# Will this change to a Trainium2 kernel pass its check?

The kernel runs 4 model parts in a row (deberta, fastc, griffin, zamba) on the 8 cores of one Trainium2 chip. It is written with Tile and Bass and kept as a source tree under src/, which a build step joins into one file. The check builds it, runs it in the instruction-level simulator with the race detector on, and compares the outputs with a reference. The source before the change passes.

## The change

~~~diff
--- a/src/common/norms.py
+++ b/src/common/norms.py
@@ -5,15 +5,11 @@
 WARM_BANK, WARM = 3, 9
 def spans(first, last):
     return [Span("ln_stats", 24 * 3, first, last, copies=2), Span("ln_mv", 8, first, last, copies=2), Span("ln_rstd", 4, first, last, copies=2)]
-def rstd_of(k, var, n, eps, scale=1.0, on_act=True):
-    nc, r = k.nc, k.sb("ln_rstd", [128, 1], F32)
-    if on_act:
-        nc.scalar.activation(out=r[:n], in_=var, func=ROOT, bias=k[f"eps{eps}"][:n], scale=scale)
-    else:
-        nc.vector.tensor_scalar(out=r[:n], in0=var, scalar1=scale, scalar2=eps, op0=ALU.mult, op1=ALU.add)
-        nc.gpsimd.tensor_tensor(out=r[:n], in0=r[:n], in1=k["neghalf"][:n], op=ALU.pow)
+def rstd_of(k, var, n, eps, scale=1.0):
+    r = k.sb("ln_rstd", [128, 1], F32)
+    k.nc.scalar.activation(out=r[:n], in_=var, func=ROOT, bias=k[f"eps{eps}"][:n], scale=scale)
     return r[:n]
-def layer_stats(k, x, eps, parts=(), add=None, dummies=WARM, jobs=0, on_act=True):
+def layer_stats(k, x, eps, parts=(), add=None, dummies=WARM, jobs=0):
     k.idle(jobs, True)
     warm.keep(k, WARM_BANK, dummies)
     n, width = x.shape
@@ -25,7 +21,7 @@
         for at in range(lo, hi, CHUNK):
             k.nc.vector.bn_stats(out=st[:n, at // CHUNK, :], in_=x[:, at : at + CHUNK])
     k.nc.vector.bn_aggr(out=mv[:n], in_=st[:n].rearrange("p a b -> p (a b)"))
-    return mv[:n, 0:1], rstd_of(k, mv[:n, 1:2], n, eps, on_act=on_act)
+    return mv[:n, 0:1], rstd_of(k, mv[:n, 1:2], n, eps)
 def normalize(k, out, x, mean, rstd):
     k.nc.vector.tensor_scalar(out=out, in0=x, scalar1=mean, scalar2=rstd, op0=ALU.subtract, op1=ALU.mult)
 def affine(k, out, between, x, mean, rstd, gain, bias):
--- a/src/deberta/attention.py
+++ b/src/deberta/attention.py
@@ -33,6 +33,5 @@
     k.stream.advance("d.out", k["d_mixr1"][0:1, 0, 0:16])
     for name in GAINS:
         vectors.spread(k, "d_" + name, k["d_" + name], D, (2, 3))
-        warm.keep(k, 1, 4)
-    warm.keep(k, 1, 4)
+        warm.keep(k, 1, 2)
 
--- a/src/fastc/attention.py
+++ b/src/fastc/attention.py
@@ -1,5 +1,5 @@
 from src.common import softmax, warm
-from src.common.kit import AF, ALU, BF, F32
+from src.common.kit import AF, ALU, BF, F32, ROOT
 from src.fastc import qkv
 from src.fastc.config import EDGE, OWN, RUN, WIN
 HALF = 384
@@ -36,6 +36,10 @@
     softmax.Section(k, [unit(i) for i in range(6)], jobs, banks).run("f_attention", PLAN, tiles)
     k.window.post("mix", out[:, 1:9].rearrange("p s t -> p (s t)"), rearrange="R (a b) (S t) -> S (R b) a t", sizes={"b": RUN})
     k.stream.advance("f.out", k["f_mixr"][0:1, 0, 0:16])
-    k.table(AF.Sigmoid)
-    warm.keep(k, 3, 14)
+    nc.gpsimd.tensor_copy(out=k.sb("tick", [1, 16])[:], in_=k["f_mixr"][0:1, 0, 0:16])
+    k.window.deliver(k["y0"][:])
+    for name in ("g_yu", "g_ri"):
+        k.stream.start_aside(name)
+    k.table(ROOT)
+    warm.keep(k, 3, 9)
 
--- a/src/fastc/conv.py
+++ b/src/fastc/conv.py
@@ -1,14 +1,13 @@
 from src.common import norms
 from src.common.arena import Banks
-from src.common.kit import AF, ALU, F32
+from src.common.kit import AF, ALU, F32, ROOT
 from src.common.matmul import accumulate, narrow, pieces, wide
 from src.fastc.config import D, EDGE, EPS, KD, OWN, TAPS, WIN
 def gated(k):
     nc, cols, w = k.nc, k["f_cols_"], k.stream.get("f_pw1")
     n, hT = k.sb("f_n", [WIN, D]), k.sb("f_hT", [128, KD, WIN])
-    mean, rstd = norms.layer_stats(k, k["f_x2"][:], EPS, dummies=12, on_act=False)
-    k.window.deliver(k["y0"][:])
-    k.stream.start_aside("g_yu")
+    mean, rstd = norms.layer_stats(k, k["f_x2"][:], EPS, dummies=12)
+    k.table(AF.Sigmoid)
     norms.normalize(k, n[:], k["f_x2"][:], mean, rstd)
     norms.turn_affine(k, Banks(k, [4, 5]), n[:], hT, lambda f: cols.at("g_c", f), lambda f: cols.at("b_c", f), order=k["f_perm"][:])
     sig, uT = k.sb("f_sig", [128, KD, WIN], F32), k.sb("f_uT", [128, KD, WIN])
@@ -29,11 +28,13 @@
 def run(k):
     nc, cols = k.nc, k["f_cols_"]
     uT = gated(k)
+    k.table(ROOT)
     ps = k.ps(0, [128, D], F32)
     for f in range(KD):
         accumulate(nc, ps[:OWN, f * 128 : (f + 1) * 128], [(uT[:, f, j : j + OWN], k["f_diag"][:, j, f, :]) for j in range(TAPS)])
     n, sT = k.sb("f_n", [OWN, D]), k.sb("f_sT", [128, KD, OWN])
-    mean, rstd = norms.layer_stats(k, ps[:OWN], EPS, on_act=False)
+    mean, rstd = norms.layer_stats(k, ps[:OWN], EPS)
+    k.table(AF.Silu)
     banks = Banks(k, [4, 5])
     for lo in range(0, KD, 2):
         def silu(_, turned, lo=lo):
@@ -43,6 +44,7 @@
         part = slice(lo * 128, (lo + 2) * 128)
         norms.normalize(k, n[:, part], ps[:OWN, part], mean, rstd)
         norms.turn(k, banks, n[:, part], 2, silu)
+    k.table(ROOT)
     w = k.stream.get("f_pw2")
     parts = pieces(k, (1,), OWN, D)
     narrow(k, parts, lambda f: sT[:, f, :], lambda f: w[:, f, :], KD, (k["f_bpw2"],))
--- a/src/fastc/ffn.py
+++ b/src/fastc/ffn.py
@@ -4,10 +4,10 @@
 from src.common.matmul import pieces
 from src.common.mlp import CHUNK, Block, feed_forward
 from src.fastc.config import D, EPS, KD, KF, OWN
-def block(k, i, x, row, out, between, meanwhile, jobs=0, dummies=0, on_act=True):
+def block(k, i, x, row, out, between, meanwhile, jobs=0, dummies=0):
     nc, cols = k.nc, k["f_cols_"]
     n, hT, hid = k.sb("f_n", [OWN, D]), k.sb("f_hT", [128, KD, OWN]), k.sb(f"f_hid{i}", [128, KF, OWN])
-    mean, rstd = norms.layer_stats(k, x, EPS, dummies=dummies, jobs=jobs, on_act=on_act)
+    mean, rstd = norms.layer_stats(k, x, EPS, dummies=dummies, jobs=jobs)
     norms.normalize(k, n[:], x, mean, rstd)
     norms.turn_affine(k, Banks(k, [4, 5]), n[:], hT, lambda f: cols.at(f"g_f{i}", f), lambda f: cols.at(f"b_f{i}", f))
     k.table(AF.Silu)
@@ -21,5 +21,5 @@
 def first(k, between, meanwhile):
     block(k, 1, k["y0"][:, :D], k["f_bf1"], k.sb("f_x1", [128, D], F32)[:OWN], between, meanwhile, dummies=7)
 def second(k, between):
-    block(k, 2, k["f_x3"][:], k["f_bf2"], k.sb("f_x4", [OWN, D], F32)[:], between, lambda: k.stream.start_aside("g_ri"), jobs=4, on_act=False)
+    block(k, 2, k["f_x3"][:], k["f_bf2"], k.sb("f_x4", [OWN, D], F32)[:], between, lambda: None, jobs=1, dummies=6)
 
--- a/src/fastc/qkv.py
+++ b/src/fastc/qkv.py
@@ -6,7 +6,7 @@
 from src.common.stream import Bundle
 from src.fastc.config import D, EDGE, EPS, HD, KD, OWN, RUN, TOKENS, WIN
 HALF = TOKENS // 2
-WAIT = 40
+WAIT = 24
 def expect(k, root):
     k.t["f_edges"] = every = [k.nc.dram_tensor(f"f_edges{i}", [8 * EDGE, D], F32)[:, :] for i in range(2)]
     k.open(root, hall=k.sb("f_hall", [128, KD // 2, 2 * TOKENS])[:], first=every[0], last=every[1], mix=k.sb("f_mixr", [128, HD // RUN, WIN])[:])
--- a/src/fastc/tail.py
+++ b/src/fastc/tail.py
@@ -3,7 +3,7 @@
 from src.fastc.config import D, EPS, OWN
 def run(k):
     x4 = k["f_x4"]
-    mean, rstd = norms.layer_stats(k, x4[:], EPS, dummies=2, jobs=5)
+    mean, rstd = norms.layer_stats(k, x4[:], EPS, dummies=4, jobs=2)
     n, y1 = k.sb("f_n5", [OWN, D], F32), k.sb("y1", [OWN, D])
     norms.affine(k, y1[:], n[:], x4[:], mean, rstd, k["f_gout"][:], k["f_bout"][:])
 
--- a/src/griffin/mlp.py
+++ b/src/griffin/mlp.py
@@ -21,7 +21,7 @@
         k.nc.scalar.activation(out=gl[:], in_=t[:], func=AF.Gelu_apprx_tanh)
     def unit(self, m):
         self.k.nc.vector.tensor_tensor(out=self.hid[:, m, :], in0=self.ps[m, 1][:], in1=self.gl[m][:], op=ALU.mult)
-    def gated(self, first, second=lambda: None):
+    def gated(self, first=lambda: None, second=lambda: None, third=lambda: None):
         self.product(0, 1)
         self.gate(0)
         self.product(1, 0)
@@ -31,9 +31,10 @@
         self.gate(1)
         self.product(2, 0)
         self.unit(1)
+        second()
         self.product(2, 1)
+        third()
         self.gate(2)
-        second()
         self.unit(2)
     def down(self):
         k, w, hid, part = self.k, self.k.stream.get("g_down"), self.hid, self.k.sb("g_part", [128, KD, HALF])
--- a/src/griffin/plan.py
+++ b/src/griffin/plan.py
@@ -53,6 +53,6 @@
         Load("g_yu", [128, KD, 2 * CH], lambda: channels("w_y", "w_u"), "f.out", "f.ffn2", aside=True),
         whole("g_gate", [128, KD, HID], tiles("w_mgate"), "f.out", "g.end"), whole("g_up", [128, KD, HID], tiles("w_mup"), "f.out", "g.end"),
         whole("g_down", [128, MH, D], tiles("w_mdown"), "f.out", "z.in"), whole("g_wo", [128, KR, 128], tiles("w_o"), "f.out", "g.mlp"),
-        Load("g_ri", [128, KR, 2 * CH], lambda: channels("w_r", "w_i"), "f.conv", "g.gate", aside=True),
+        Load("g_ri", [128, KR, 2 * CH], lambda: channels("w_r", "w_i"), "f.out", "g.gate", aside=True),
     ]
 
--- a/src/griffin/recurrent.py
+++ b/src/griffin/recurrent.py
@@ -45,6 +45,6 @@
         ts = k.sb("g_ts", [128, HALF])
         dve.tensor_tensor(out=ts[:n], in0=trail[i][:n], in1=sides[i][:n], op=ALU.mult)
         sends.append(lambda post=post, ts=ts: post(k, "t", half, ts))
-    k.t["g_trails"], k.t["g_made"] = trail, [keep[0][:], keep[1][:EXT], thi[0][:], trail[0][:], trail[1][:EXT]]
+    k.t["g_trails"], k.t["g_made"] = trail, [keep[0][:], keep[1][:EXT], thi[0][:], trail[0][:]]
     return sends
 
--- a/src/schedule.py
+++ b/src/schedule.py
@@ -81,12 +81,12 @@
     g_inproj.gather(k)
     g_inproj.prepare(k)
     z_inputs.build_rest(k)
-    k.idle(12, True)
+    k.idle(8, True)
     g_inproj.residual(k)
     parts = [g_inproj.project(k, half) for half in range(2)]
     k.window.deliver(k["y1"][:])
     export.store(k, 1, k["y1_root"])
-    k.idle(4)
+    k.idle(3)
     g_channels.expect(k, **z_inproj.destinations(k))
     k.table(AF.Exp)
     sums = [g_recurrent.gates(k, half, banks) for half, banks in enumerate(((0, 1, 2), (3, 6, 7)))]
@@ -99,7 +99,7 @@
     g_output.send_squares(k, 0, g_output.project(k, 0))
     for send in sends[1]:
         send()
-    warm.keep(k, 4, 16)
+    k.idle(7)
     k.t["g_hiddens"] = hiddens = [g_mlp.Hidden(k, half, banks) for banks in [Banks(k, [0, 1, 2, 3])] for half in range(2)]
     hiddens[0].product(0, 0)
     hiddens[0].norm()
@@ -112,13 +112,16 @@
 def zamba(k):
     y2, y3 = [export.columns(k, 2, 2, 128, half) for half in range(2)], [export.tile(k, "y3_all", 256) for _ in range(2)]
     last = k["g_hiddens"][1]
+    squares = []
+    def block():
+        g_mlp.finish(k, 0)
+        squares.append(z_inproj.gather(k))
     last.product(0, 0)
-    last.gated(lambda: None)
+    last.gated(second=block, third=lambda: z_inproj.send_squares(k, squares[0]))
     k.table(ROOT)
     z_inproj.prepare(k)
-    g_mlp.finish(k, 0)
-    z_inproj.gather(k)
     last.down()
+    k.idle(len(k.jobs))
     def behind(i):
         if i == 0:
             z_ssd.split_run(k)
--- a/src/zamba/inproj.py
+++ b/src/zamba/inproj.py
@@ -9,7 +9,9 @@
 def gather(k):
     own = k["y2T"][:, :TOKENS]
     k.window.post("z_h", own, repeat="R p t -> S p R t")
-    k.window.post("z_ss", rms.add_squares(k, "z", 7, rms.squares(k, "z", own, True))[:], repeat="R p t -> S (R p) t")
+    return rms.squares(k, "z", own, True)
+def send_squares(k, sq):
+    k.window.post("z_ss", rms.add_squares(k, "z", 7, sq)[:], repeat="R p t -> S (R p) t")
 def residual(k):
     k.nc.gpsimd.tensor_copy(out=k.sb("z_x", [128, 2, TOKENS])[:], in_=k["z_h"][:, ds((k.rank("gpsimd") % 4) * 2, 2), :])
 def product(k, bank, at, n):
--- a/src/zamba/plan.py
+++ b/src/zamba/plan.py
@@ -8,7 +8,7 @@
 def spans():
     s = Span
     out = [
-        s("z_h", KB * ROW, "g.proj", "z.ssd"), s("z_ss8", 2 * ROW, "g.proj", "z.proj"), s("z_x", 2 * ROW, "z.proj", "z.out"), s("z_wf", KB * COLS * 2, "f.ffn2", "z.ssd"), s("z_gains", 2 * KB * 256, "f.qkv", "g.out"),
+        s("z_h", KB * ROW, "g.proj", "z.ssd"), s("z_ss8", 2 * ROW, "g.proj", "z.proj"), s("z_x", 2 * ROW, "z.proj", "z.out"), s("z_wf", KB * COLS * 2, "f.ffn2", "z.ssd"), s("z_gains", 2 * KB * 256, "f.qkv", "z.in"),
         s("z_diag", TAPS * TILES * 256, "g.in", "z.conv"), s("z_mask", 256, "d.end", "z.ssd"), s("z_sel", HEADS * 256, "d.end", "z.ssd"), s("z_run3", ROW, "d.end", "z.ssd"), s("z_dskip", HEADS * 256, "g.in", "z.ssd"), s("z_one", 4 * TOKENS, "d.end", "z.ssd"),
         s("z_negA", 4, "f.qkv", "z.ssd"), s("z_skip", 4 * HEADS, "g.in"), s("z_dtw", 2 * KB * HEADS * 2, "d.mlp", "z.in"), s("z_skip16", 2 * HEADS, "d.out", "g.in"),
         s("z_gz", 2 * HEADS * ROW, "z.conv", "z.ssd"), s("z_gzo", 2 * HEADS * ROW, "z.conv", "z.ssd"), s("z_t", 2 * ROW, "z.conv", copies=3), s("z_th", 2 * ROW, "z.conv", copies=3), s("z_ct", 2 * ROW, "z.proj", "z.conv", copies=3), s("z_rest", 2 * ROW, "z.proj", "z.conv"), s("z_mid", ROW, "z.proj", "z.conv"), s("z_u", TILES * (TOKENS + PAD + 1) * 2, "z.in", "z.conv"),
@@ -34,8 +34,8 @@
     pg = [((every, every, slice(i * STATE, (i + 1) * STATE)), u[:, :, ds(group + INNER + 2 * i * STATE, STATE)]) for i in range(2)]
     out = [
         Load("z_v", [128, 2 * KB, CH], [((every,) * 3, u[:, :, ds(k.rank("sync") * CH, CH)])], "f.qkv", "g.in"),
-        Load("z_z", [128, 2 * KB, CH], [((every,) * 3, z)], "f.out", "g.out"),
-        Load("z_pg", [128, 2 * KB, 2 * STATE], pg, "f.qkv", "g.in"),
+        Load("z_z", [128, 2 * KB, CH], [((every,) * 3, z)], "f.out", "z.in"),
+        Load("z_pg", [128, 2 * KB, 2 * STATE], pg, "f.qkv", "g.mlp"),
     ]
     return out + [Load("z_wo", [128, HEADS, D], [((every,) * 3, tiles("w_o"))], "z.proj", "z.out")]
 
~~~

## Review

The change moves loads, delivers, activation tables and spans across several files. This look asks in which order schedule.py runs the phases.

~~~text
$ cat -n src/schedule.py | sed -n '1,80p'
1	from contextlib import ExitStack
2	from src.common import consts, export, mlp, warm
3	from src.common.arena import Arena, Banks
4	from src.common.counts import CountSets
5	from src.common.kit import AF, ROOT, Kit
6	from src.common.stream import Stream
7	from src.deberta import attention as d_attention
8	from src.deberta import inputs as d_inputs
9	from src.deberta import mlp as d_mlp
10	from src.deberta import output as d_output
11	from src.deberta import plan as d_plan
12	from src.deberta import qkv as d_qkv
13	from src.deberta.config import STAGES as D_STAGES
14	from src.fastc import attention as f_attention
15	from src.fastc import conv as f_conv
16	from src.fastc import ffn as f_ffn
17	from src.fastc import inputs as f_inputs
18	from src.fastc import output as f_output
19	from src.fastc import plan as f_plan
20	from src.fastc import qkv as f_qkv
21	from src.fastc import tail as f_tail
22	from src.fastc.config import STAGES as F_STAGES
23	from src.griffin import channels as g_channels
24	from src.griffin import inproj as g_inproj
25	from src.griffin import inputs as g_inputs
26	from src.griffin import mlp as g_mlp
27	from src.griffin import output as g_output
28	from src.griffin import plan as g_plan
29	from src.griffin import recurrent as g_recurrent
30	from src.griffin.config import STAGES as G_STAGES
31	from src.zamba import inproj as z_inproj
32	from src.zamba import inputs as z_inputs
33	from src.zamba import output as z_output
34	from src.zamba import plan as z_plan
35	from src.zamba import ssd as z_ssd
36	from src.zamba.config import STAGES as Z_STAGES
37	STAGES = D_STAGES + F_STAGES + G_STAGES + Z_STAGES
38	def load_inputs(k):
39	    d_inputs.load(k)
40	    f_inputs.load(k)
41	def load_later_inputs(k):
42	    g_inputs.load(k)
43	    z_inputs.load(k)
44	def build_griffin(k):
45	    k["g_cols_"].build(k, 4)
46	    g_inputs.build(k)
47	    k.table(ROOT)
48	def build_zamba(k):
49	    k["z_cols_"].build(k, 6)
50	    z_inputs.build(k)
51	def deberta(k):
52	    d_inputs.turn_x(k)
53	    d_qkv.first(k)
54	    d_attention.run(k)
55	    k.rank("scalar")
56	    k.table(ROOT)
57	    f_inputs.patterns(k)
58	    f_inputs.spread_tables(k)
59	    z_inputs.load_steps(k)
60	    load_later_inputs(k)
61	    d_output.run(k)
62	    return d_mlp.run(k, lambda: f_inputs.build(k), lambda: f_inputs.turn(k))
63	def fastc(k, rest):
64	    y0 = export.rows(k, 0, 96, 768)
65	    f_qkv.expect(k, y0)
66	    def behind_norm():
67	        rest()
68	        z_inputs.patterns(k)
69	    f_ffn.first(k, lambda: build_griffin(k), behind_norm)
70	    f_qkv.run(k, lambda: build_zamba(k))
71	    f_attention.run(k)
72	    f_output.run(k)
73	    f_conv.run(k)
74	    export.store(k, 0, y0)
75	    z_inputs.fold_weights(k)
76	    k.t["y1_root"] = y1 = export.rows(k, 1, 96, 512)
77	    g_inproj.expect(k, y1)
78	    f_ffn.second(k, lambda: (g_inputs.fold_weights(k), k.table(ROOT)))
79	    f_tail.run(k)
80	def griffin(k):
~~~

Lines 81 to 160 of src/schedule.py come next. This look asks how the Griffin and Zamba parts call gated, gather and idle.

~~~text
$ cat -n src/schedule.py | sed -n '81,160p'
81	    g_inproj.gather(k)
82	    g_inproj.prepare(k)
83	    z_inputs.build_rest(k)
84	    k.idle(12, True)
85	    g_inproj.residual(k)
86	    parts = [g_inproj.project(k, half) for half in range(2)]
87	    k.window.deliver(k["y1"][:])
88	    export.store(k, 1, k["y1_root"])
89	    k.idle(4)
90	    g_channels.expect(k, **z_inproj.destinations(k))
91	    k.table(AF.Exp)
92	    sums = [g_recurrent.gates(k, half, banks) for half, banks in enumerate(((0, 1, 2), (3, 6, 7)))]
93	    sends = [g_recurrent.scan(k, half, sums[half], *parts[half]) for half in range(1)]
94	    for send in sends[0]:
95	        send()
96	    sends.append(g_recurrent.scan(k, 1, sums[1], *parts[1]))
97	    k.table(ROOT)
98	    warm.follow(k, 3, k["g_made"])
99	    g_output.send_squares(k, 0, g_output.project(k, 0))
100	    for send in sends[1]:
101	        send()
102	    warm.keep(k, 4, 16)
103	    k.t["g_hiddens"] = hiddens = [g_mlp.Hidden(k, half, banks) for banks in [Banks(k, [0, 1, 2, 3])] for half in range(2)]
104	    hiddens[0].product(0, 0)
105	    hiddens[0].norm()
106	    squares = []
107	    hiddens[0].gated(lambda: squares.append(g_output.project(k, 1)))
108	    g_output.send_squares(k, 1, squares[0])
109	    k.table(ROOT)
110	    hiddens[0].down()
111	    hiddens[1].norm()
112	def zamba(k):
113	    y2, y3 = [export.columns(k, 2, 2, 128, half) for half in range(2)], [export.tile(k, "y3_all", 256) for _ in range(2)]
114	    last = k["g_hiddens"][1]
115	    last.product(0, 0)
116	    last.gated(lambda: None)
117	    k.table(ROOT)
118	    z_inproj.prepare(k)
119	    g_mlp.finish(k, 0)
120	    z_inproj.gather(k)
121	    last.down()
122	    def behind(i):
123	        if i == 0:
124	            z_ssd.split_run(k)
125	            z_inproj.residual(k)
126	            k.stream.advance("z.proj", k["z_h"][0:1, 0, 0:16])
127	        if i == 3:
128	            z_output.expect(k, *y2, *y3)
129	            z_ssd.token_columns(k)
130	            k.window.deliver(g_mlp.rows(k, 0)[:])
131	            export.store(k, 2, y2[0])
132	    z_inproj.project(k, behind)
133	    z_ssd.scaled_values(k)
134	    z_ssd.products(k)
135	    z_ssd.spreads(k)
136	    z_ssd.fades(k)
137	    def link(h):
138	        if h < 2:
139	            z_ssd.links(k, *((0, 1), (1, 3))[h])
140	    z_inproj.gates(k, link)
141	    mixes = [z_ssd.mix(k, t) for t in range(2)]
142	    g_mlp.finish(k, 1)
143	    squares = [z_ssd.squares(k, t, ps) for t, (ps, _) in enumerate(mixes)]
144	    z_output.project(k, 0, mixes[0][1])
145	    for t in range(2):
146	        z_output.send_squares(k, t, squares[t])
147	    k.window.deliver(g_mlp.rows(k, 1)[:], 1)
148	    export.store(k, 2, y2[1], 256)
149	    k.table(ROOT)
150	    z_output.project(k, 1, mixes[1][1])
151	    z_output.residual_rows(k)
152	    warm.keep(k, 4, 6)
153	    for t in range(2):
154	        k.window.deliver(z_output.finish(k, t)[:], 2 + t)
155	        export.store(k, 3, y3[t], 128 * t)
156	    k.window.close()
157	def run(tc, ins, outs):
158	    k = Kit(tc, ins, outs)
159	    with ExitStack() as stack:
160	        spans = consts.spans(STAGES[0], STAGES[-1]) + warm.spans(STAGES[0], STAGES[-1]) + mlp.spans("d.mlp", "f.ffn2") + d_plan.spans() + f_plan.spans() + g_plan.spans() + z_plan.spans()
~~~

src/schedule.py imports Arena from src/common/arena.py. This look asks how Span stages decide byte placement.

~~~text
$ cat -n src/common/arena.py | sed -n '1,65p'
1	import random
2	from concourse import bass
3	SBUF_BYTES = 192 * 1024
4	BANK_BYTES = 2048
5	BANKS = 8
6	ALIGN = 32
7	TRIES = 400
8	class Span:
9	    def __init__(self, name, nbytes, first, last=None, copies=1):
10	        self.name, self.first, self.last, self.copies = name, first, last or first, copies
11	        self.nbytes = -(-nbytes // ALIGN) * ALIGN
12	def lay_out(spans, stages):
13	    at = {s: i for i, s in enumerate(stages)}
14	    named = {}
15	    for s in spans:
16	        one = named.setdefault(s.name, (s.nbytes, s.copies, []))
17	        assert one[:2] == (s.nbytes, s.copies) and at[s.first] <= at[s.last], s.name
18	        one[2].append((at[s.first], at[s.last]))
19	    def size(item):
20	        return item[1][0] * item[1][1]
21	    def life(item):
22	        return sum(b - a + 1 for a, b in item[1][2])
23	    seed = random.Random(1)
24	    for _ in range(TRIES):
25	        by_size, by_life, noise = seed.uniform(0.5, 2.5), seed.uniform(0, 3), seed.uniform(0, 1)
26	        order = sorted(named.items(), key=lambda x: -(size(x) ** by_size) * life(x) ** by_life * seed.uniform(1 - noise / 2, 1 + noise))
27	        plan, peak = place(order)
28	        if peak <= SBUF_BYTES:
29	            return plan
30	    use = [sum(size(item) for item in named.items() if any(a <= i <= b for a, b in item[1][2])) // 1024 for i in range(len(stages))]
31	    raise AssertionError(f"no plan fits: KB used by stage are {dict(zip(stages, use))}")
32	def place(items):
33	    placed, plan = [], {}
34	    for name, (nbytes, copies, lives) in items:
35	        size = nbytes * copies
36	        busy = sorted((o, o + n) for o, n, other in placed if any(x <= b and a <= y for a, b in lives for x, y in other))
37	        off = 0
38	        for lo, hi in busy:
39	            if off + size <= lo:
40	                break
41	            off = max(off, hi)
42	        placed.append((off, size, lives))
43	        plan[name] = (off, nbytes, copies)
44	    return plan, max(o + n for o, n, _ in placed)
45	class Arena:
46	    def __init__(self, tc, stack, spans, stages):
47	        self.plan = lay_out(spans, stages)
48	        self.turn = {}
49	        self.sbuf = stack.enter_context(tc.tile_pool(name="arena", bufs=1))
50	        self.psum = stack.enter_context(tc.tile_pool(name="banks", bufs=1, space=bass.MemoryType.PSUM))
51	    def sb(self, name, shape, dtype):
52	        off, nbytes, copies = self.plan[name]
53	        i = self.turn.get(name, 0)
54	        self.turn[name] = i + 1
55	        return self.sbuf.tile(shape, dtype, name=f"{name}_{i}", tag=f"{name}_{i}", offset=off + nbytes * (i % copies))
56	    def ps(self, bank, shape, dtype):
57	        i = self.turn["bank"] = self.turn.get("bank", 0) + 1
58	        return self.psum.tile(shape, dtype, name=f"ps{i}", tag=f"ps{i}", offset=bank * BANK_BYTES)
59	class Banks:
60	    def __init__(self, kit, banks, width=1):
61	        self.kit, self.banks, self.width, self.i = kit, banks, width, 0
62	    def take(self, shape, dtype):
63	        bank = self.banks[self.i % len(self.banks)]
64	        self.i += 1
65	        return self.kit.ps(bank, shape, dtype)
~~~

The function place in arena.py lets names share bytes when their stage ranges are disjoint. A hazard is a tile used outside its range, such as w_z_z, w_z_pg, z_gains or w_g_ri. This look asks which ranges the Zamba plan sets for z_gains, z_wf and the weights, before the change.

~~~text
$ cat -n src/zamba/plan.py | sed -n '1,40p'
1	from src.common import rms
2	from src.common.arena import Span
3	from src.common.columns import Columns, row, rows_of
4	from src.common.kit import ds
5	from src.common.stream import Load
6	from src.zamba.config import CH, COLS, D, HEADS, INNER, KB, PAD, STATE, TAPS, TILES, TOKENS
7	ROW = TOKENS * 2
8	def spans():
9	    s = Span
10	    out = [
11	        s("z_h", KB * ROW, "g.proj", "z.ssd"), s("z_ss8", 2 * ROW, "g.proj", "z.proj"), s("z_x", 2 * ROW, "z.proj", "z.out"), s("z_wf", KB * COLS * 2, "f.ffn2", "z.ssd"), s("z_gains", 2 * KB * 256, "f.qkv", "g.out"),
12	        s("z_diag", TAPS * TILES * 256, "g.in", "z.conv"), s("z_mask", 256, "d.end", "z.ssd"), s("z_sel", HEADS * 256, "d.end", "z.ssd"), s("z_run3", ROW, "d.end", "z.ssd"), s("z_dskip", HEADS * 256, "g.in", "z.ssd"), s("z_one", 4 * TOKENS, "d.end", "z.ssd"),
13	        s("z_negA", 4, "f.qkv", "z.ssd"), s("z_skip", 4 * HEADS, "g.in"), s("z_dtw", 2 * KB * HEADS * 2, "d.mlp", "z.in"), s("z_skip16", 2 * HEADS, "d.out", "g.in"),
14	        s("z_gz", 2 * HEADS * ROW, "z.conv", "z.ssd"), s("z_gzo", 2 * HEADS * ROW, "z.conv", "z.ssd"), s("z_t", 2 * ROW, "z.conv", copies=3), s("z_th", 2 * ROW, "z.conv", copies=3), s("z_ct", 2 * ROW, "z.proj", "z.conv", copies=3), s("z_rest", 2 * ROW, "z.proj", "z.conv"), s("z_mid", ROW, "z.proj", "z.conv"), s("z_u", TILES * (TOKENS + PAD + 1) * 2, "z.in", "z.conv"),
15	        s("z_uc", TILES * ROW, "z.proj", "z.ssd"), s("z_dt", 2 * ROW, "z.proj", "z.ssd", copies=4), s("z_run", 64, "z.proj", "z.ssd"),
16	        s("z_G", 384 * 2, "z.conv", "z.ssd"), s("z_fade", HEADS * 384 * 2, "z.conv", "z.ssd"), s("z_link", HEADS * 384 * 2, "z.conv", "z.ssd"),
17	        s("z_vd", 2 * HEADS * 256, "z.conv", "z.ssd"), s("z_mg", HEADS * 512, "z.ssd", copies=2), s("z_mo", HEADS * 256, "z.ssd", "z.out", copies=2),
18	        s("z_part", 4 * ROW, "z.out", copies=4), s("z_got", 4 * ROW, "z.proj", "z.end", copies=4), s("z_xrows", 2 * ROW, "z.ssd", "z.end"), s("y3", ROW, "z.out", "z.end", copies=2), s("y3_all", 2 * D, "g.end", "z.end", copies=2), s("zo_ss8", ROW, "z.proj", "z.end", copies=2),
19	    ]
20	    out += Columns.spans("z_cols", 16 + TAPS * TILES + HEADS + 2, "d.out", "f.qkv", "z.end")
21	    return out + rms.spans("z", TOKENS, "g.end", "z.ssd") + rms.spans("zo", TOKENS // 2, "z.ssd", "z.end", wide=HEADS, sums=2)
22	def columns(k, engine):
23	    def v(name):
24	        return k.ins["zamba_" + name]
25	    group = (k.rank(engine) // 4) * STATE
26	    at = [k.rank(engine) * CH + i * 128 for i in range(HEADS)] + [group + INNER, group + INNER + 2 * STATE]
27	    entries = [("g_a", rows_of(v("g_a")))] + [(f"taps{i}", [(0, v("taps")[:, ds(c, 128)])]) for i, c in enumerate(at)]
28	    return Columns("z_cols", entries + [("g_o", rows_of(v("g_o"))), ("dt_bias", row(v("dt_bias"))), ("a_log", row(v("a_log")))])
29	def loads(k):
30	    every = slice(None)
31	    def tiles(name):
32	        return k.ins["zamba_" + name].rearrange("(k p) n -> p k n", p=128)
33	    z, u, group = tiles("w_z"), tiles("w_u"), (k.rank("sync") // 4) * STATE
34	    pg = [((every, every, slice(i * STATE, (i + 1) * STATE)), u[:, :, ds(group + INNER + 2 * i * STATE, STATE)]) for i in range(2)]
35	    out = [
36	        Load("z_v", [128, 2 * KB, CH], [((every,) * 3, u[:, :, ds(k.rank("sync") * CH, CH)])], "f.qkv", "g.in"),
37	        Load("z_z", [128, 2 * KB, CH], [((every,) * 3, z)], "f.out", "g.out"),
38	        Load("z_pg", [128, 2 * KB, 2 * STATE], pg, "f.qkv", "g.in"),
39	    ]
40	    return out + [Load("z_wo", [128, HEADS, D], [((every,) * 3, tiles("w_o"))], "z.proj", "z.out")]
~~~

The schedule calls gated with block and send_squares at new positions. This look asks which PSUM banks Hidden takes and what g_mlp.finish uses, for a clash with product, gate and unit.

~~~text
$ cat -n src/griffin/mlp.py | sed -n '1,55p'
1	from src.common import pipeline, rms
2	from src.common.kit import AF, ALU, BF, F32
3	from src.common.matmul import accumulate, add_up
4	from src.common.pipeline import Product
5	from src.griffin.config import D, EPS, HALF, KD, MH, TOKENS
6	N_BANK = 7
7	class Hidden:
8	    def __init__(self, k, half, banks):
9	        self.k, self.half, self.banks, self.ps, self.gl = k, half, banks, {}, {}
10	        self.hid = k.sb("g_hid", [128, MH, HALF])
11	    def product(self, m, up):
12	        k, w = self.k, self.k.stream.get("g_up" if up else "g_gate")
13	        ps = self.ps[m, up] = self.banks.take([128, HALF], F32)
14	        accumulate(k.nc, ps[:], [(w[:, f, m * 128 : (m + 1) * 128], k[f"g_hall{self.half}"][:, f, :]) for f in range(KD)])
15	    def norm(self):
16	        self.rb = self.k.t[f"g_rb{self.half}"] = rms.inverse(self.k, "g", N_BANK, self.k[f"g_ss{self.half}"], D, EPS)
17	    def gate(self, m):
18	        k, t = self.k, self.k.sb("g_t", [128, HALF], F32)
19	        gl = self.gl[m] = k.sb("g_gl", [128, HALF], F32)
20	        k.nc.vector.tensor_tensor(out=t[:], in0=self.ps[m, 0][:], in1=self.rb[:], op=ALU.mult)
21	        k.nc.scalar.activation(out=gl[:], in_=t[:], func=AF.Gelu_apprx_tanh)
22	    def unit(self, m):
23	        self.k.nc.vector.tensor_tensor(out=self.hid[:, m, :], in0=self.ps[m, 1][:], in1=self.gl[m][:], op=ALU.mult)
24	    def gated(self, first, second=lambda: None):
25	        self.product(0, 1)
26	        self.gate(0)
27	        self.product(1, 0)
28	        first()
29	        self.unit(0)
30	        self.product(1, 1)
31	        self.gate(1)
32	        self.product(2, 0)
33	        self.unit(1)
34	        self.product(2, 1)
35	        self.gate(2)
36	        second()
37	        self.unit(2)
38	    def down(self):
39	        k, w, hid, part = self.k, self.k.stream.get("g_down"), self.hid, self.k.sb("g_part", [128, KD, HALF])
40	        products = [Product([(w[:, m, f * 128 : (f + 1) * 128], hid[:, m, :]) for m in range(MH)], part[:, f, :]) for f in range(KD)]
41	        pipeline.run(k, f"g_down{self.half}", products, (4, 5, 6, 7), [w, hid, part], HALF)
42	        k.window.post(f"got{self.half}", part[:], rearrange="R p S t -> S p R t")
43	def finish(k, half):
44	    here = slice(half * HALF, (half + 1) * HALF)
45	    y2T = k["y2T"] if half else k.sb("y2T", [128, TOKENS])
46	    ps, y = k.ps(3 + half, [128, HALF], F32), k.sb("g_y", [128, HALF], F32)
47	    add_up(k, ps[:], k[f"g_got{half}"])
48	    k.nc.vector.tensor_tensor(out=y[:], in0=ps[:], in1=k[f"g_rb{half}"][:], op=ALU.mult)
49	    k.nc.vector.tensor_tensor(out=y2T[:, here], in0=y[:], in1=k["g_x1"][:, here], op=ALU.add)
50	def rows(k, half):
51	    ps, out = k.ps(6, [128, 2, 128], BF), k.sb("g_rows", [128, 2, 128])
52	    for a in range(2):
53	        k.nc.tensor.transpose(ps[:, a, :], k["y2T"][:, half * HALF + a * 128 : half * HALF + (a + 1) * 128], k["ident"][:])
54	    k.nc.vector.tensor_copy(out=out[:], in_=ps[:])
55	    return out
~~~

The plan shows w_z_v ending at g.in, while w_z_pg, w_z_z and z_gains get later ends. Hazards: deferred jobs reading w_z_v after g.in, SBUF fit, bank 3 and 7 reuse, Pool order around y0. This look asks what each deferred job reads.

~~~text
$ cat -n src/zamba/inputs.py | sed -n '1,50p'
1	from src.common.fold import gains, jobs, narrow_job
2	from src.common.kit import AF, ALU, F32
3	from src.common.taps import diagonals
4	from src.common.stream import Bundle
5	from src.zamba.config import CH, COLS, HEADS, KB, STATE, TAPS, TILES, TOKENS
6	from src.zamba.plan import columns
7	from src.zamba.ssd import ROWS
8	FAR = -1.0e30
9	def load(k):
10	    k.t["z_cols_"] = cols = columns(k, "gpsimd")
11	    small = Bundle(k, "z_small", k.nc.gpsimd)
12	    cols.load(k, small)
13	    small.dma_start(out=k.sb("z_skip16", [128, HEADS])[:], in_=k.ins["zamba_skip"].partition_broadcast(128))
14	    small.start()
15	def load_steps(k):
16	    tiny = Bundle(k, "z_tiny", k.nc.gpsimd)
17	    tiny.dma_start(out=k.sb("z_dtw", [128, 2 * KB, HEADS])[:], in_=k.ins["zamba_w_dt"].rearrange("(k p) n -> p k n", p=128))
18	    tiny.start()
19	def patterns(k):
20	    nc = k.nc
21	    mask = k.sb("z_mask", [128, 128])
22	    nc.gpsimd.memset(mask[:], 0.0)
23	    nc.gpsimd.affine_select(out=mask[:], in_=mask[:], pattern=[[1, 128]], compare_op=ALU.is_ge, fill=FAR, base=0, channel_multiplier=-1)
24	    sel = k.sb("z_sel", [ROWS, HEADS, 128])
25	    nc.gpsimd.memset(sel[:], 0.0)
26	    for q in range(0, ROWS, 32):
27	        nc.gpsimd.tensor_copy(out=sel[q : q + HEADS], in_=k["ident"][:HEADS, :HEADS].unsqueeze(2).broadcast_to([HEADS, HEADS, 128]))
28	    nc.gpsimd.memset(k.sb("z_run3", [ROWS, TOKENS])[:], 0.0)
29	    nc.gpsimd.memset(k.sb("z_one", [HEADS, TOKENS], F32)[:], 1.0)
30	def build(k):
31	    cols = k["z_cols_"]
32	    gains(k, "z_gains", 2 * KB, lambda i: cols.at("g_a", i))
33	    neg = k.sb("z_negA", [HEADS, 1], F32)
34	    k.nc.scalar.activation(out=neg[:], in_=cols.at("a_log"), func=AF.Exp)
35	    k.nc.vector.tensor_scalar(out=neg[:], in0=neg[:], scalar1=-1.0, scalar2=None, op0=ALU.mult)
36	def build_rest(k):
37	    nc, cols = k.nc, k["z_cols_"]
38	    nc.vector.tensor_copy(out=k.sb("z_skip", [128, HEADS], F32)[:], in_=k["z_skip16"][:])
39	    diagonals(k, k.sb("z_dskip", [128, HEADS, 128])[:], 128, lambda h: k["z_skip"][:, h : h + 1])
40	    diag = k.sb("z_diag", [128, TILES, TAPS, 128])
41	    for i in range(TILES):
42	        diagonals(k, diag[:, i], 128, lambda j: cols.at(f"taps{i}", j), 0.5)
43	def fold_weights(k):
44	    wf = k.sb("z_wf", [128, KB, COLS])
45	    def part(at, n):
46	        return wf[:, :, at : at + n]
47	    k.later(*jobs(k, part(CH, CH), lambda: k.stream.get("z_v"), "z_gains", KB))
48	    k.later(*jobs(k, part(2 * CH, 2 * STATE), lambda: k.stream.get("z_pg"), "z_gains", KB))
49	    k.later(narrow_job(k, part(2 * CH + 2 * STATE, HEADS), lambda: k["z_dtw"], "z_gains", KB))
50	    k.later(*jobs(k, part(0, CH), lambda: k.stream.get("z_z"), "z_gains", KB))
~~~

The number of jobs and their order decide which stage each runs in, because idle pops a fixed count. This look asks how fold.py splits a weight into jobs and which operands and engines they use.

~~~text
$ cat -n src/common/fold.py | sed -n '1,29p'
1	from src.common.kit import BF, F32
2	from src.common.taps import diagonals
3	BANKS = (4, 5)
4	def gains(k, name, n, col):
5	    diag = k.sb(name, [128, n, 128], BF)
6	    diagonals(k, diag[:], 128, col)
7	def jobs(k, out, raw, diag, n_k):
8	    def one(kt, act_only=False):
9	        w, n = raw(), out.shape[2]
10	        ps = k.ps(BANKS[kt % 2], [128, 512], F32)
11	        for i, part in enumerate((kt, n_k + kt)):
12	            k.nc.tensor.matmul(ps[:, :n], lhsT=k[diag][:, part, :], rhs=w[:, part, :], start=i == 0, stop=i == 1)
13	        if kt % 2 or act_only:
14	            k.nc.scalar.copy(out=out[:, kt, :], in_=ps[:, :n])
15	        else:
16	            k.nc.vector.tensor_copy(out=out[:, kt, :], in_=ps[:, :n])
17	    return [lambda act_only=False, kt=kt: one(kt, act_only) for kt in range(n_k)]
18	def narrow_job(k, out, raw, diag, n_k):
19	    def all_tiles(act_only=False):
20	        w, n = raw(), out.shape[2]
21	        ps = k.ps(BANKS[0], [128, n_k, n], F32)
22	        for kt in range(n_k):
23	            for i, part in enumerate((kt, n_k + kt)):
24	                k.nc.tensor.matmul(ps[:, kt, :], lhsT=k[diag][:, part, :], rhs=w[:, part, :], start=i == 0, stop=i == 1)
25	        if act_only:
26	            k.nc.scalar.copy(out=out, in_=ps[:])
27	        else:
28	            k.nc.vector.tensor_copy(out=out, in_=ps[:])
29	    return all_tiles
~~~

The Zamba size KB fixes the number of fold jobs. This look asks for the constants and the stage list in the Zamba config file.

~~~text
$ grep -rnE '^[A-Z, ]+ = |STAGES' src/zamba/config.py
1:TOKENS, D, BLOCK, INNER, STATE = 256, 2048, 1024, 4096, 128
2:HEADS, HD = 4, 128
3:CH = HEADS * HD
4:KB = BLOCK // 128
5:TILES = HEADS + 2
6:COLS = 2 * CH + 2 * STATE + HEADS
7:FT = D // 128
8:TAPS, PAD = 4, 3
9:EPS = 1e-5
10:STAGES = ["z.in", "z.proj", "z.conv", "z.ssd", "z.out", "z.end"]
11:ALL = ("core_a", "core_b", "hbm")
12:SPEC = {"zamba_w_z": (None, ALL), "zamba_w_dt": (None, ALL), "zamba_w_o": (ALL, None)}
~~~

The jobs count is settled: 8 for z_v, 8 for z_pg, 1 for z_dtw, 8 for z_z; the first 11 cover z_v before project. In the change k.idle(3) and k.idle(7) pop ten more, and the last four run right after last.down, which uses banks 4 to 7 through the pipeline helper. This look asks how pipeline.run allocates, waits on and releases those banks.

~~~text
$ cat -n src/common/pipeline.py | sed -n '1,22p'
1	from src.common.kit import F32
2	class Product:
3	    def __init__(self, pairs, out):
4	        self.pairs, self.out = pairs, out
5	def run(k, name, products, banks, tiles, n):
6	    nc, counts = k.nc, k.counts.take()
7	    ps = [k.ps(bank, [128, n], F32) for bank in banks]
8	    left, done = [], {}
9	    with k.tc.tile_critical(name=name, done=done):
10	        for i, p in enumerate(products):
11	            slot, engine = ps[i % len(ps)], ("dve", "act")[i % 2]
12	            if i >= len(ps):
13	                counts.wait("pe", left[i - len(ps)])
14	            last = len(p.pairs) - 1
15	            for j, (lhsT, rhs) in enumerate(p.pairs):
16	                dst = slot[:] if len(rhs.shape) == 2 else slot[:].rearrange("p (a b) -> p a b", a=rhs.shape[1])
17	                inst = nc.tensor.matmul(dst, lhsT=lhsT, rhs=rhs, start=j == 0, stop=j == last)
18	            counts.wait(engine, counts.tick("pe", inst))
19	            src = slot[:] if len(p.out.shape) == 2 else slot[:].rearrange("p (a b) -> p a b", a=p.out.shape[1])
20	            inst = nc.scalar.copy(out=p.out, in_=src) if engine == "act" else nc.vector.tensor_copy(out=p.out, in_=src)
21	            left.append(counts.tick(engine, inst))
22	        done.update(counts.done([*tiles, *ps]))
~~~

The split of gather puts product(2, 1) between rms.squares and rms.add_squares. This look asks how many copies that tile has and which bank and engine are used.

~~~text
$ cat -n src/common/rms.py | sed -n '1,32p'
1	from src.common.arena import Span
2	from src.common.kit import AF, ALU, BF, F32, ROOT
3	def spans(prefix, n, first, last, factors=1, wide=1, sums=1):
4	    return [Span(f"{prefix}_sq", 2 * n * wide, first, last, copies=2), Span(f"{prefix}_ss", 4 * n, first, last, copies=sums),
5	            Span(f"{prefix}_rms", 4 * n // 128, first, last, copies=sums), Span(f"{prefix}_rb", 4 * n, first, last, copies=factors)]
6	def squares(k, prefix, tile, on_dve=False):
7	    sq = k.sb(f"{prefix}_sq", list(tile.shape), BF)
8	    if on_dve:
9	        k.nc.vector.tensor_tensor(out=sq[:], in0=tile, in1=tile, op=ALU.mult)
10	    else:
11	        k.nc.scalar.activation(out=sq[:], in_=tile, func=AF.Square)
12	    return sq
13	def add_squares(k, prefix, bank, sq):
14	    n, pieces = sq.shape[-1], [sq[:]] if len(sq.shape) == 2 else [sq[:, i, :] for i in range(sq.shape[1])]
15	    ps, row = k.ps(bank, [128, n], F32), k.sb(f"{prefix}_ss", [1, n], F32)
16	    for i, piece in enumerate(pieces):
17	        k.nc.tensor.matmul(ps[:1], lhsT=k["ones"][:, 0:1], rhs=piece, start=i == 0, stop=i == len(pieces) - 1)
18	    k.nc.vector.tensor_copy(out=row[:], in_=ps[:1])
19	    return row
20	def factors(k, prefix, bank, every, count, eps):
21	    tiles = every.shape[1] // 128
22	    ps, r = k.ps(bank, [128, tiles], F32), k.sb(f"{prefix}_rms", [128, tiles], F32)
23	    for t in range(tiles):
24	        k.nc.tensor.matmul(ps[:, t : t + 1], lhsT=every[:, t * 128 : (t + 1) * 128], rhs=k["ones8"][:, 0:1], start=True, stop=True)
25	    k.nc.scalar.activation(out=r[:], in_=ps[:], func=ROOT, bias=k[f"eps{eps}"][:], scale=1.0 / count)
26	    return r
27	def inverse(k, prefix, bank, every, count, eps):
28	    n = every.shape[1]
29	    ps, rb = k.ps(bank, [128, n], F32), k.sb(f"{prefix}_rb", [128, n], F32)
30	    k.nc.tensor.matmul(ps[:], lhsT=k["ones8"][:], rhs=every[:], start=True, stop=True)
31	    k.nc.scalar.activation(out=rb[:], in_=ps[:], func=ROOT, bias=k[f"eps{eps}"][:], scale=1.0 / count)
32	    return rb
~~~

rms takes bank 7 for add_squares and keeps two squares tiles; hidden 1 draws bank 3 for (0,1) and (2,1), with finish(0) between them after unit(0). This look asks whether any caller still passes on_act, and who reads g_made, WAIT and y0.

~~~text
$ grep -rnE 'on_act|g_made|WAIT|"y0"|gated\(|rstd_of|start_aside|\.gather\(|g_trails' src
src/griffin/inproj.py:18:    rstd = norms.rstd_of(k, ss[:OWN, 0:1], OWN, EPS, 1.0 / BLOCK)
src/griffin/mlp.py:24:    def gated(self, first, second=lambda: None):
src/griffin/recurrent.py:42:        start = k["g_trails"][i][:n, HALF - 1 :] if half else 0.0
src/griffin/recurrent.py:48:    k.t["g_trails"], k.t["g_made"] = trail, [keep[0][:], keep[1][:EXT], thi[0][:], trail[0][:], trail[1][:EXT]]
src/deberta/mlp.py:15:    y, n, y0 = k.sb("d_y2", [OWN, D], F32), k.sb("d_n2", [OWN, D], F32), k.sb("y0", [OWN, D])
src/deberta/plan.py:19:        Span("d_y2", D * 4, "d.end", "f.ffn1"), Span("d_n2", D * 4, "d.end", "f.ffn1"), Span("y0", D * 2, "d.end", "f.out"),
src/deberta/qkv.py:13:def take_keys(k, i, lo, ps, on_act):
src/deberta/qkv.py:16:    if on_act:
src/schedule.py:81:    g_inproj.gather(k)
src/schedule.py:98:    warm.follow(k, 3, k["g_made"])
src/schedule.py:107:    hiddens[0].gated(lambda: squares.append(g_output.project(k, 1)))
src/schedule.py:116:    last.gated(lambda: None)
src/schedule.py:120:    z_inproj.gather(k)
src/common/stream.py:42:    def start_aside(self, name):
src/common/softmax.py:15:    def __init__(self, q, key, bias, pT, qt, on_act, needs=(), after=None):
src/common/softmax.py:16:        self.q, self.key, self.bias, self.pT, self.qt, self.on_act, self.needs, self.after = q, key, bias, pT, qt, on_act, needs, after
src/common/softmax.py:103:        u, engine = self.units[i], "act" if self.units[i].on_act else "dve"
src/common/softmax.py:108:        inst = self.nc.scalar.copy(out=dst, in_=self.tr[i % 2][:]) if u.on_act else self.nc.vector.tensor_copy(out=dst, in_=self.tr[i % 2][:])
src/common/norms.py:8:def rstd_of(k, var, n, eps, scale=1.0, on_act=True):
src/common/norms.py:10:    if on_act:
src/common/norms.py:16:def layer_stats(k, x, eps, parts=(), add=None, dummies=WARM, jobs=0, on_act=True):
src/common/norms.py:28:    return mv[:n, 0:1], rstd_of(k, mv[:n, 1:2], n, eps, on_act=on_act)
src/fastc/conv.py:6:def gated(k):
src/fastc/conv.py:9:    mean, rstd = norms.layer_stats(k, k["f_x2"][:], EPS, dummies=12, on_act=False)
src/fastc/conv.py:10:    k.window.deliver(k["y0"][:])
src/fastc/conv.py:11:    k.stream.start_aside("g_yu")
src/fastc/conv.py:31:    uT = gated(k)
src/fastc/conv.py:36:    mean, rstd = norms.layer_stats(k, ps[:OWN], EPS, on_act=False)
src/fastc/attention.py:15:    def mix(bank, first, last, on_act):
src/fastc/attention.py:20:            if on_act:
src/fastc/attention.py:23:        engine = "act" if on_act else "dve"
src/fastc/ffn.py:7:def block(k, i, x, row, out, between, meanwhile, jobs=0, dummies=0, on_act=True):
src/fastc/ffn.py:10:    mean, rstd = norms.layer_stats(k, x, EPS, dummies=dummies, jobs=jobs, on_act=on_act)
src/fastc/ffn.py:22:    block(k, 1, k["y0"][:, :D], k["f_bf1"], k.sb("f_x1", [128, D], F32)[:OWN], between, meanwhile, dummies=7)
src/fastc/ffn.py:24:    block(k, 2, k["f_x3"][:], k["f_bf2"], k.sb("f_x4", [OWN, D], F32)[:], between, lambda: k.stream.start_aside("g_ri"), jobs=4, on_act=False)
src/fastc/qkv.py:9:WAIT = 40
src/fastc/qkv.py:62:    warm.keep(k, 3, WAIT)
~~~

No caller outside norms, conv and ffn passes on_act to layer_stats. The diff adds an nc.gpsimd copy to fastc attention. This look asks whether nc is bound in run there, and what stands ahead of the tick, the deliver and the aside loads.

~~~text
$ cat -n src/fastc/attention.py | sed -n '1,40p'
1	from src.common import softmax, warm
2	from src.common.kit import AF, ALU, BF, F32
3	from src.fastc import qkv
4	from src.fastc.config import EDGE, OWN, RUN, WIN
5	HALF = 384
6	PLAN = """S0 S1 V0 M0 E0 M1 R0 Z0 S2 E1 T0 M2 R1 Z1 S3 E2 v0 C0 T1 W1 M3 R2 Z2 S4 E3 C1 T2 W1 M4 R3 Z3 S5 E4 C2 T3 X0 M5 R4 Z4 E5 R5 Z5 C3 T4 W1
7	C4 T5 x0 X1 C5 x1 X2 x2"""
8	def run(k):
9	    nc, banks, bias = k.nc, [k.ps(bank, [128, 512], F32) for bank in (6, 7)], k["f_cols_"].at("bv")
10	    out = k.sb("f_mix", [64, 10, WIN])
11	    left, right = slice(OWN, OWN + EDGE), slice(OWN + EDGE, WIN)
12	    nc.gpsimd.memset(out[:, 1, left], 0.0)
13	    nc.gpsimd.memset(out[:, 8, right], 0.0)
14	    turned = [k.sb("sm_pT", [128, softmax.KT, HALF], BF) for _ in range(2)]
15	    def mix(bank, first, last, on_act):
16	        n, lo = last - first, first % 3 * softmax.QT
17	        ps = banks[bank][:64, : n * softmax.QT]
18	        got = ps.rearrange("p (u r t) -> p r u t", u=n, r=8)
19	        def take(dst, src):
20	            if on_act:
21	                return nc.scalar.activation(out=dst, in_=src, func=AF.Identity, bias=bias, scale=1.0)
22	            return nc.vector.tensor_scalar(out=dst, in0=src, scalar1=bias, scalar2=None, op0=ALU.add)
23	        engine = "act" if on_act else "dve"
24	        outs = [(engine, lambda: take(out[:, 1:9, first * RUN : last * RUN].rearrange("p r (u t) -> p r u t", u=n), got))]
25	        if first == 0:
26	            outs.append((engine, lambda: take(out[:, 0:8, right], got[:, :, 0, :EDGE]), True))
27	        if last == 6:
28	            outs.append((engine, lambda: take(out[:, 2:10, left], got[:, :, n - 1, RUN - EDGE :]), True))
29	        needs = [f"C{i}" for i in range(first, last)] + ["v0"]
30	        return softmax.Job(bank, lambda: [softmax.mix(ps, lambda kt: k["f_va"][:, kt, :], turned[first // 3], slice(lo, lo + n * softmax.QT))], needs, outs)
31	    def unit(i):
32	        at = i % 3 * softmax.QT
33	        return softmax.Unit(lambda: k["f_qTs"][i // 3][:, at : at + softmax.QT], lambda: k["f_kT"][:], None, turned[i // 3], i % 3, i in (1, 3))
34	    jobs = {"V0": qkv.values(k, banks[0]), "X0": mix(1, 0, 3, True), "X1": mix(0, 3, 5, False), "X2": mix(1, 5, 6, False)}
35	    tiles = [k[n] for n in ("f_kT", "f_va", "f_hall", "f_cols", "zeros")] + [*k["f_qTs"], out, *banks, k.stream.get("f_qkv")]
36	    softmax.Section(k, [unit(i) for i in range(6)], jobs, banks).run("f_attention", PLAN, tiles)
37	    k.window.post("mix", out[:, 1:9].rearrange("p s t -> p (s t)"), rearrange="R (a b) (S t) -> S (R b) a t", sizes={"b": RUN})
38	    k.stream.advance("f.out", k["f_mixr"][0:1, 0, 0:16])
39	    k.table(AF.Sigmoid)
40	    warm.keep(k, 3, 14)
~~~

Closed on read lines: job ranges, banks 2, 3 and 7, the removed parameter on_act. Open: the SBUF fit, since the arena search was not replayed. The question left is whether the changed kernel passes.

## Verdict

1. The change alters job timing, an ACT-only rstd_of, earlier y0, g_yu and g_ri issue, and work inside gated.
2. Jobs (zamba/inputs.py 47-50, KB 8): 8 z_v, 8 z_pg, 1 dtw, 8 z_z. Before: 4+5+12+4 = 25. Now 1+2+8 = 11 precede g_inproj.project, so z_v ends at g.in; +3+7 = 21 finishes z_pg and dtw before Hidden (g.mlp). The last 4 follow last.down, with z_z and z_gains extended to z.in.
3. Banks: the jobs take 4 and 5. Griffin gates use 0-3, 6, 7. pipeline.run lists its PSUM tiles in done, and those PSUM tiles have no later reader.
4. Hidden 1 starts at bank 2. Bank 3 goes (0,1), read by unit(0); finish(0); then (2,1). Bank 7's norm is read before send_squares.
5. got0 is posted by hiddens[0].down; z_h, z_ss, got1 keep their order.
6. y0 lives to f.out and its deliver now runs there, in the same window; Pool's tick follows the mix post. nc is bound (attention.py 9).
7. trail[1] leaves only a warm-up list; scan still uses g_trails.
8. Weighs most: SBUF fit, with w_g_ri at f.out and longer Zamba spans. g_ri already lay at f.conv and f.ffn2. The layout search was not replayed, so this stays open; it likely fits.

Forecast: passes.

## The check

~~~text
tile_stack_deberta_fastc_griffin_zamba.py: 50 modules, 2082 lines
Relative error of output 0 in the simulator: 3.491e-03
Relative error of output 1 in the simulator: 4.755e-03
Relative error of output 2 in the simulator: 7.027e-03
Relative error of output 3 in the simulator: 8.076e-03
1 passed
~~~

## What the pass rests on

The run passed with all four outputs near the reference. One candidate is the place of block: finish(0) takes bank 3 after unit(0) has read it. This look asks how the library treats a tile slot whose previous tile is still used.

~~~text
$ grep -rnE 'waiting for tile slot|waiting for release|def release|released|last_use|overlap' lib/concourse
(library or docs, not printed)
~~~

The same question needs the exact line of the changed schedule. This look asks where the changed src/schedule.py passes block to gated, so that a patch can name the line.

~~~text
$ grep -rnE 'gated\(|def block|second\(\)|first\(\)' src
src/griffin/mlp.py:24:    def gated(self, first=lambda: None, second=lambda: None, third=lambda: None):
src/griffin/mlp.py:28:        first()
src/griffin/mlp.py:34:        second()
src/schedule.py:107:    hiddens[0].gated(lambda: squares.append(g_output.project(k, 1)))
src/schedule.py:116:    def block():
src/schedule.py:120:    last.gated(second=block, third=lambda: z_inproj.send_squares(k, squares[0]))
src/fastc/conv.py:6:def gated(k):
src/fastc/conv.py:30:    uT = gated(k)
src/fastc/ffn.py:7:def block(k, i, x, row, out, between, meanwhile, jobs=0, dummies=0):
~~~

The tile stub lies in lib/concourse/tile_rust.pyi, with release at line 174. The schedule line to patch is 120. This look asks what the docs say on freeing a slot when a tile at the same offset is made.

~~~text
$ grep -rnE 'slot|release|offset=' docs
(library or docs, not printed)
~~~

lib/concourse/tile_rust.pyi holds the tile stub, with release at line 174. This look asks what that stub says about offset and when an older tile gives way.

~~~text
$ grep -rnE 'offset|deadlock|older|implicit|last (use|access|reader)' lib/concourse/tile_rust.pyi
(library or docs, not printed)
~~~

The stub names offset at line 128 as an argument of tile and speaks of ready instructions at line 686, without a rule on older tiles. This look asks whether lines 120 to 185 tell what a later tile at the same offset waits for.

~~~text
$ cat -n lib/concourse/tile_rust.pyi | sed -n '118,185p'
(library or docs, not printed)
~~~

The stub lines 118 to 185 did not show what a later tile at the same offset waits for. Another candidate is the drain count k.idle(len(k.jobs)) after last.down: 25 jobs less the 21 popped earlier leave four. The question is whether the gate products then read unwritten z_wf bytes.

The change pops 1, 2, 8, 3 and 7 of the 25 fold jobs before hidden 0, 21 in sum. k.idle(len(k.jobs)) after last.down runs the other four, which write k-tiles 4 to 7 of columns 0 to CH of z_wf from w_z_z. Without them gate(h) in src/zamba/inproj.py still multiplies z_wf over all KB = 8 k-tiles, so its matmul should read bytes that no job has written through z_wf: a bad read. No later idle call runs them.

~~~diff
--- a/src/schedule.py
+++ b/src/schedule.py
@@ -121,7 +121,7 @@
     k.table(ROOT)
     z_inproj.prepare(k)
     last.down()
-    k.idle(len(k.jobs))
+    k.idle(0)
     def behind(i):
         if i == 0:
             z_ssd.split_run(k)
~~~

Bad read: the build succeeds, and the simulator stops in a matmul of the Zamba gates on z_wf, calling its bytes uninitialized or potentially conflicting with an earlier tensor at the same place.

~~~text
tile_stack_deberta_fastc_griffin_zamba.py: 50 modules, 2082 lines
E   concourse.bass_interp.WorkerFailure: Worker process crashed during simulation: 1 (exit code 1), 2 (exit code 1), 3 (exit code 1), 4 (exit code 1), 5 (exit code 1), 6 (exit code 1), 7 (exit code 1), 8 (exit code 1)
E   Worker 1 raised RuntimeError: Attempt to read data for sbuf tensor z_wf_0_2752 (id: 210) accessed memory that's potentially conflicting with
E     - w_f_pw1_0_1050 (debug: Some(OpDebugInfo(OpDebugInfoData { op_name: None, tensorizer_id: None, filename: Some("tile_stack_deberta_fastc_griffin_zamba.py"), lineno: Some(112), bass_funcname: Some("common_arena__Arena.sb"), kernel_name: Some("test_tile_stack_deberta_fastc_griffin_zamba:timed_kernel"), 
E    [len(self.mem_ids) = 389]
E   caused by RuntimeError: in instruction I-8954: OpDebugInfo(OpDebugInfoData { op_name: None, tensorizer_id: None, filename: Some("tile_stack_deberta_fastc_griffin_zamba.py"), lineno: Some(385), bass_funcname: Some("common_matmul__accumulate"), kernel_name: Some("test_tile_stack_deberta_fastc_griffin_zamba:timed_kernel"), 
E   (The other workers' errors are in this exception's `raised`, and on stderr.)
1 failed
~~~

## Why

In src/zamba/inputs.py, fold_weights queues 25 jobs that fill z_wf. The change pops 1, 2, 8, 3 and 7 of them, and k.idle(len(k.jobs)) in src/schedule.py runs the last four after last.down, ahead of the Zamba gates. The changed kernel passed; with only that drain set to k.idle(0), a matmul in accumulate read z_wf bytes potentially conflicting with w_f_pw1. This bears out the drain; the runs do not isolate the extended spans of z_gains, w_z_z and w_z_pg, the bank 3 order, the earlier y0 delivery or the SBUF fit. In these runs z_wf held when all 25 jobs ran before the Zamba gates, as 4+5+12+4 did before the change, and failed when only 21 ran.

Read before the verdict: src/schedule.py:1-80, src/schedule.py:81-160, src/common/arena.py:1-65, src/zamba/plan.py:1-40, src/griffin/mlp.py:1-55, src/zamba/inputs.py:1-50, src/common/fold.py:1-29, src/common/pipeline.py:1-22, src/common/rms.py:1-32, src/fastc/attention.py:1-40.
